# Will this change to a Trainium2 kernel pass its check?

The kernel runs 3 model parts in a row (gemma, jetmoe, whisper) on the 8 cores of one Trainium2 chip. It is written with Tile and Bass and kept as a source tree under src/, which a build step joins into one file. The check builds it, runs it in the instruction-level simulator with the race detector on, and compares the outputs with a reference. The source before the change passes.

## The change

~~~diff
--- a/src/common/plan.py
+++ b/src/common/plan.py
@@ -60,6 +60,7 @@
     "keep": _at(_GEMMA, "wd", 16384, 2048),
     "temp": _at(_GEMMA, "wd", 18432, 3584),
     "junk": _at(_GEMMA, "hid", 0, 4096),
+    "hs": _at(_GEMMA, "part0", 2048, 1408),
     "send": _at(_GEMMA, "work", 0, 8192),
     "dense_a": _at(_GEMMA, "hid", 0, 11264),
     "dense_b": _at(_GEMMA, "rows", 0, 11264),
@@ -121,7 +122,7 @@
         "outT": (1, 1, 7, 7),
         "all": tuple(range(N_BANKS)),
         "shared": (0, 0, 0, 7),
-        "shared_turned": (0, 0, 0, 6),
+        "shared_turned": 7,
         "shared_rows": 7,
         "gathered": 1,
         "cut": ({"vector": 0, "scalar": 1}, {"vector": 2, "scalar": 3}, {"vector": 4}, {"scalar": 5}),
--- a/src/gemma/order_mlp.py
+++ b/src/gemma/order_mlp.py
@@ -43,22 +43,26 @@
     for j in range(3):
         gate_up_wide(k, g, j, 3 * (g - 1) + j)
 def down_tile(k, t, hand_on, meanwhile=lambda: None):
-    chunks = partial(k, t)
+    chunks, last = partial(k, t), t == NT - 1
+    run(chunks, 1)
+    if t > 1:
+        share(k, t - 2, "z")
     run(chunks, 2)
+    meanwhile()
+    run(chunks, 1)
     if t > 1:
         output_columns(k, t - 2)
-    run(chunks, 1)
+    if last:
+        sum_parts(k, t - 1)
+    run(chunks)
+    if last:
+        share(k, t - 1, "z")
+    send_parts(k, t)
     if t > 1:
         hand_on(t - 2)
-    meanwhile()
-    run(chunks, 1)
-    if t:
+    if t and not last:
         sum_parts(k, t - 1)
-    run(chunks)
-    if t:
-        share(k, t - 1, "z")
-    send_parts(k, t)
 def end(k):
     k.ex_out.settle()
-    k.map.free("keep", "mine", "part0", "part1", "parts")
+    k.map.free("keep", "mine", "part1", "parts")
 
--- a/src/jetmoe/dispatch.py
+++ b/src/jetmoe/dispatch.py
@@ -33,15 +33,17 @@
     parts = [part[:, b : b + 1] for part in k.rs_parts]
     split(k.nc, *parts, k.rstd[:, b : b + 1])
     for n, part in enumerate(parts):
-        copy(k.nc, DVE, k.rs_wide[:, n, b], part.to_broadcast([P, P]))
+        copy(k.nc, DVE, k.rs_wide[b][:, n], part.to_broadcast([P, P]))
+def slot_scales_place(k):
+    return k.bank[6][:, 2 * STRIDE : 2 * STRIDE + CAP]
 def slot_scales(k, b):
-    out = k.bank[6][:, 2 * STRIDE : 2 * STRIDE + CAP]
+    out = slot_scales_place(k)
     for n in range(2):
         k.nc.tensor.matmul(
-            out, k.rs_wide[:, n, b], k.pick[:, b, :], start=False, stop=(b, n) == (TB - 1, 1), skip_group_check=True
+            out, k.rs_wide[b][:, n], k.pick[:, b, :], start=False, stop=(b, n) == (TB - 1, 1), skip_group_check=True
         )
-    if b == TB - 1:
-        copy(k.nc, DVE, k.slot_rstd[:], out)
+def take_slot_scales(k):
+    return copy(k.nc, DVE, k.slot_rstd[:], slot_scales_place(k))
 def evacuate_gathered(k):
     banks = k.bank[k.map.banks("gathered") :]
     for n, first in enumerate(range(0, ND, PER_BANK)):
--- a/src/jetmoe/order.py
+++ b/src/jetmoe/order.py
@@ -17,7 +17,7 @@
     window_starts,
 )
 from src.jetmoe.routed import Pipeline, gate_section, up_section, up_start_section
-from src.jetmoe.shared import shared_activate, shared_gather, shared_products, shared_rows_exchange, shared_turn
+from src.jetmoe.shared import shared_activate, shared_gather, shared_products, shared_rows_exchange
 def begin_ring(k):
     k.pieces, k.fed = weight_pieces(k.ins), 0
     place_ring(k)
@@ -55,9 +55,10 @@
 def begin_start(k):
     place_start(k)
     k.warm = Warm(k, make_zeros(k, "zeros"), lambda bank: k.bank[bank])
-    k.hs = {}
 def take_tile(k, b):
     gather_tile(k, b)
+    if b == TB - 1:
+        evacuate_gathered(k)
     sum_squares(k, b)
     keep_own_rows(k, b)
 def scale_tile(k, b):
@@ -68,22 +69,15 @@
     run(steps, 1)
     meanwhile()
     run(steps)
-    if b < TB - 1:
-        k.hs[b] = shared_activate(k, b)
-def turn_tile(k, b):
-    shared_turn(k, b, k.hs[b])
+    shared_activate(k, b)
 def last_tile(k):
-    b = TB - 1
-    for earlier in range(b):
+    for earlier in range(TB - 1):
         slot_scales(k, earlier)
     registers(k)
     last_bank(k)
-    take_tile(k, b)
-    scale_tile(k, b)
     k.tc.mark_branch_hint_location(FALL_BACK, "LikelyTaken", [PE, DVE, POOL])
-    share_tile(k, b)
-    evacuate_gathered(k)
-    slot_scales(k, b)
+    take_tile(k, TB - 1)
+    scale_tile(k, TB - 1)
     k.map.free("junk")
 FALL_BACK = "fall_back"
 def fall_back(k):
@@ -101,7 +95,7 @@
         arrival.wait()
     place_routed(k)
     up_section(k, k.p)
-    k.map.free("sg", "hs_all")
+    k.map.free("sg", "hs_all", "hs")
     place_send(k)
 def start_rows(k):
     down_start_section(k, k.p)
--- a/src/jetmoe/plan.py
+++ b/src/jetmoe/plan.py
@@ -48,9 +48,9 @@
     k.hsT = m.tile("rows", "hsT", [P, 2, T])
     k.s_send = m.tile("rows", "s_send", [P, TB, DSL])
     k.slot_rstd = m.tile("rows", "slot_rstd", [P, CAP], F32)
-    k.hs_last = m.tile("rows", "hs_last", [P, FSL])
-    k.sg_last = m.tile("rows", "sg_last", [P, FSL], F32)
-    k.rs_wide = m.tile("keep", "rs_wide", [P, 2, TB, P])
+    k.sg_shared = m.tile("rows", "sg_shared", [P, FSL], F32)
+    k.hs = [m.tile("hs", f"hs{b}", [P, FSL]) for b in range(TB)]
+    k.rs_wide = [m.tile("rows" if b == TB - 1 else "keep", f"rs_wide{b}", [P, 2, P]) for b in range(TB)]
     k.rs_parts = [m.tile("temp", name, [P, TB]) for name in ("rs_hi", "rs_lo")]
     k.junk = m.tile("junk", "junk", [P, D])
     k.bank = [m.bank("all", [P, 512], turn=i) for i in range(N_BANKS - 1)]
--- a/src/jetmoe/routed.py
+++ b/src/jetmoe/routed.py
@@ -4,10 +4,13 @@
 from src.jetmoe.config import (
     BLOCKS_PER_PIECE, CAP, HEAD, ND, NF, N_BANKS, N_GROUPS, N_PIECES, PER_BANK, SUMS, TB, UP_START,
 )
-from src.jetmoe.shared import shared_activate, shared_down_products, shared_turn, take_shared_rows
+from src.jetmoe.dispatch import slot_scales, take_slot_scales
+from src.jetmoe.shared import (
+    shared_activate, shared_down_products, shared_products, shared_turn, take_shared_rows, take_turned,
+)
 class Pipeline:
     def __init__(self, k):
-        for name in ("started", "descending", "tile3", "scaled", "gated", "weighed", "upped", "filled", "summed", "taken", "sent"):
+        for name in ("started", "descending", "tile3", "slots", "scaled", "gated", "weighed", "upped", "filled", "summed", "taken", "sent"):
             setattr(self, name, k.sems.one(name))
         for name in ("full", "cut", "turned", "rows"):
             setattr(self, name, k.sems.many(name, N_GROUPS))
@@ -44,13 +47,22 @@
     return [(j, f) for b in range(banks) for j in range(HEAD) for f in range(PER_BANK * b, min(PER_BANK * (b + 1), NF))]
 UP_STARTED = -(-UP_START * NF // BLOCKS_PER_PIECE)
 def gate_projection(k, p):
-    cut = 6 * PER_BANK
-    order = head(6) + [(j, f) for j in range(HEAD) for f in range(cut, NF)]
-    order += [(j, f) for j in range(HEAD, ND) for f in range(NF)]
-    def finish_shared():
-        shared_turn(k, TB - 1, k.hs_last, p)
-        k.nc.tensor.wait_ge(p.tile3, 4)
-    Projection(k, p, 0).run(order, {(0, cut): finish_shared})
+    cut, rows, wait = 6 * PER_BANK, HEAD + 2, k.nc.tensor.wait_ge
+    order = head(6) + [(j, f) for j in range(HEAD, rows) for f in range(cut)]
+    for fs in (range(cut, NF - 1), (NF - 1,)):
+        order += [(j, f) for j in range(rows) for f in fs]
+    order += [(j, f) for j in range(rows, ND) for f in range(NF)]
+    def last_tile():
+        slot_scales(k, TB - 1)
+        for _ in shared_products(k, TB - 1):
+            pass
+        k.last_shared.then_inc(p.tile3, 1)
+    def turn_all():
+        wait(p.tile3, 3)
+        shared_turn(k).then_inc(p.tile3, 1)
+    Projection(k, p, 0).run(
+        order, {(HEAD, 0): last_tile, (0, cut): turn_all, (0, NF - 1): lambda: wait(p.tile3, 5)}
+    )
 def up_projection_rest(k, p):
     for b in range(TB):
         j = UP_START + b
@@ -72,7 +84,8 @@
     for b, fs in gate_banks():
         n = fs.stop - fs.start
         src, sg, scale = SUMS.of_bank(k.bank[b], n), k.sg[:, fs, :], slot_scale(k, n)
-        step(nc.vector, [(p.filled, b + 1)], lambda: nc.vector.tensor_tensor(sg, src, scale, mult), p.scaled)
+        waits = [(p.slots, 1), (p.filled, b + 1)]
+        step(nc.vector, waits, lambda: nc.vector.tensor_tensor(sg, src, scale, mult), p.scaled)
         step(nc.scalar, [(p.scaled, b + 1)], lambda: nc.scalar.activation(sg, sg, AF.Silu), p.gated)
     for b, fs in gate_banks():
         sg, scale = k.sg[:, fs, :], slot_scale(k, fs.stop - fs.start)
@@ -85,12 +98,15 @@
 def gate_section(k, p):
     nc = k.nc
     slots = k.ring.holding(0, N_PIECES)
-    used = [k.hsT, k.hs_last, k.sg_last, k.rstd, k.const.ident, k.sg, k.hT, k.slot_rstd, *k.bank]
-    with critical(k, "gate", {(p.tile3, 4): used + slots}):
+    used = [k.hsT, *k.hs, k.sg_shared, k.rstd, k.const.ident, k.sg, k.hT, k.slot_rstd, *k.bank]
+    used += [k.rs_wide[-1], k.pick, k.ws, k.x_main, k.x_rest]
+    with critical(k, "gate", {(p.tile3, 5): used + slots}):
         k.shape_reg = nc.tensor.shape_register(0)
         nc.tensor.move_shape([k.shape_reg], [[(1, k.n_slots)]])
-        shared_activate(k, TB - 1, p)
         gate_projection(k, p)
+        step(nc.vector, [(p.tile3, 1)], lambda: take_slot_scales(k), p.slots)
+        shared_activate(k, TB - 1, p.tile3)
+        step(nc.scalar, [(p.tile3, 4)], lambda: take_turned(k), p.tile3)
         activate_gate(k, p)
 def up_start_section(k, p):
     wait = k.nc.tensor.wait_ge
--- a/src/jetmoe/shared.py
+++ b/src/jetmoe/shared.py
@@ -1,16 +1,20 @@
-from src.common.matmul import accumulate_in_steps, copy, turn
+from src.common.matmul import accumulate, copy, turn
 from src.common.steps import step
-from src.common.types import ACT, AF, ALU, BF16, F32, N_CORES, P, ts
-from src.jetmoe.config import DSL, FSA, FSB, FSJ, FSL, OWN, STRIDE, TB
+from src.common.types import ACT, AF, ALU, BF16, N_CORES, P, ts
+from src.jetmoe.config import DSL, FSA, FSB, FSJ, FSL, OWN, TB
 from src.jetmoe.dispatch import turned_blocks
 def shared_bank(k, b):
     return k.bank[k.map.banks("shared")[b]]
 def shared_products(k, b):
     out = shared_bank(k, b)[:, 0 : 2 * FSL].rearrange("p (n f) -> p n f", n=2)
-    yield from accumulate_in_steps(k.nc, out, [(x, k.ws[:, :, n, :]) for n, x in enumerate(turned_blocks(k, b))], (7,))
-def shared_activate(k, b, p=None):
+    pairs = [(x, k.ws[:, :, n, :]) for n, x in enumerate(turned_blocks(k, b))]
+    half = len(pairs) // 2
+    accumulate(k.nc, out, pairs[:half], last=False)
+    yield
+    k.last_shared = accumulate(k.nc, out, pairs[half:], first=False)
+def shared_activate(k, b, sem=None):
     nc, bank = k.nc, shared_bank(k, b)
-    rs = k.rstd[:, b : b + 1]
+    rs, sg, hs = k.rstd[:, b : b + 1], k.sg_shared, k.hs[b]
     def by_block(ap):
         return ap.rearrange("p (i j) -> p j i", j=FSJ)
     def activate():
@@ -18,23 +22,19 @@
     def multiply():
         out, up = hs[:].rearrange("p (j i) -> p j i", j=FSJ), by_block(bank[:, FSL : 2 * FSL])
         return nc.vector.scalar_tensor_tensor(out, up, rs, by_block(sg[:]), ALU.mult, ALU.mult)
-    sg = k.map.tile("temp", f"sg{b}", [P, FSL], F32) if p is None else k.sg_last
-    hs = k.map.tile("temp", f"hs{b}", [P, FSL], BF16) if p is None else k.hs_last
-    sem = p and p.tile3
-    step(nc.scalar, [], activate, sem)
-    step(nc.vector, [(sem, 1)] if p else [], multiply, sem)
-    return hs
-def turned_place(k, b):
-    bank, at = k.map.banks("shared_turned")[b], 2 * (STRIDE + 2 if b == TB - 1 else 512 - P)
-    return k.bank[bank][:].bitcast(BF16)[:, at : at + 2 * P]
-def shared_turn(k, b, hs, p=None):
-    nc, tb, sem = k.nc, turned_place(k, b), p and p.tile3
-    moves = [(tb[:, 0:P], hs[:, 0:FSA]), (tb[0:FSB, P : 2 * P], hs[:, FSA:FSL])]
-    def copies():
-        copy(nc, ACT, k.hsT[:, 0, ts(b, P)], tb[:, 0:P])
-        return copy(nc, ACT, k.hsT[0:FSB, 1, ts(b, P)], tb[0:FSB, P : 2 * P])
-    step(nc.tensor, [(sem, 2)] if p else [], lambda: turn(nc, k.const.ident, moves), sem)
-    step(nc.scalar, [(sem, 3)] if p else [], copies, sem)
+    step(nc.scalar, [(sem, 1)] if sem else [], activate, sem)
+    step(nc.vector, [(sem, 2)] if sem else [], multiply, sem)
+def turned_places(k):
+    bank = k.bank[k.map.banks("shared_turned")][:].bitcast(BF16).rearrange("p (a b q) -> p a b q", a=2, b=TB)
+    return bank[:, 0], bank[0:FSB, 1]
+def shared_turn(k):
+    for place, f in zip(turned_places(k), (slice(0, FSA), slice(FSA, FSL))):
+        last = turn(k.nc, k.const.ident, [(place[:, b, :], hs[:, f]) for b, hs in enumerate(k.hs)])
+    return last
+def take_turned(k):
+    for a, (place, rows) in enumerate(zip(turned_places(k), (FSA, FSB))):
+        last = copy(k.nc, ACT, k.hsT[0:rows, a, :].rearrange("p (b q) -> p b q", b=TB), place)
+    return last
 def shared_gather(k):
     nj = P // 16
     return [
--- a/src/schedule.py
+++ b/src/schedule.py
@@ -12,7 +12,7 @@
 from src.jetmoe.loads import load_gates
 from src.jetmoe.order import (
     begin_ring, begin_start, end, fall_back, feed, finish_batch, first_part, fourth_part, last_tile, projections, rows,
-    scale_tile, second_part, share_tile, start_rows, take_tile, third_part, turn_tile,
+    scale_tile, second_part, share_tile, start_rows, take_tile, third_part,
 )
 from src.jetmoe.plan import place_gates, place_x as place_x_jetmoe
 from src.whisper.config import D as D_WHISPER
@@ -47,24 +47,22 @@
     third_part(j)
     down_tile(g, 3, hand_on, lambda: fourth_part(j))
     g.map.free("wd", "hid")
+    g.ex_out.release(g.part[0])
+    g.map.free("part0")
     begin_start(j)
     take_tile(j, 0)
-    take_tile(j, 1)
-    output_columns(g, 2)
     scale_tile(j, 0)
     share_tile(j, 0)
+    output_columns(g, 2)
+    take_tile(j, 1)
     hand_on(2)
     scale_tile(j, 1)
-    share_tile(j, 1)
-    turn_tile(j, 0)
     sum_parts(g, 3)
-    turn_tile(j, 1)
-    share(g, 3, "z")
+    share_tile(j, 1, lambda: share(g, 3, "z"))
     take_tile(j, 2)
     output_columns(g, 3)
     scale_tile(j, 2)
     share_tile(j, 2, lambda: hand_on(3))
-    turn_tile(j, 2)
     feed(j, 10, g.ex_out.last_send)
     last_tile(j)
     end_gemma(g)
~~~

## Review

The diff adds a region "hs" at part0 offset 2048 with length 1408 in src/common/plan.py and moves "shared_turned" to bank 7. Which other regions of the same file lie in part0, wd, rows and work?

~~~text
$ cat -n src/common/plan.py | sed -n '20,99p'
20	        "h2": 18432,
21	        "wr": 9216,
22	        "w0": 24576,
23	        "w1": 24576,
24	        "w2": 24576,
25	        "work": 22400,
26	        "keep": 4288,
27	        "gates": 256,
28	    },
29	)
30	_ALL = {"const": (_end(_GEMMA, "gates"), 1568)}
31	def _at(spans, name, offset, size):
32	    return (spans[name][0] + offset, size)
33	_GEMMA |= {
34	    "wd": (0, 41472),
35	    "hid": (41472, 9216),
36	    "part0": (50688, 4608),
37	    "parts": _at(_GEMMA, "h2", 0, 9216),
38	    "part1": _at(_GEMMA, "h2", 9216, 4608),
39	    "rows": _at(_GEMMA, "w2", 0, 18432),
40	    "mine": _at(_GEMMA, "w2", 18432, 4736),
41	}
42	def _slots(*places):
43	    spans = [_at(_GEMMA, name, offset + 8192 * i, 8192) for name, offset, count in places for i in range(count)]
44	    return {f"slot{i}": span for i, span in enumerate(spans)}
45	_JETMOE = {
46	    **_slots(("mixT", 0, 3), ("w0", 0, 3), ("w1", 0, 1), ("wr", 0, 1), ("wd", 0, 3)),
47	    "xT": _at(_GEMMA, "w1", 8192, 16384),
48	    "xrest": _at(_GEMMA, "mixT", 24576, 2048),
49	    "shared": _at(_GEMMA, "work", 0, 16896),
50	    "early": _at(_GEMMA, "work", 16896, 5504),
51	    "gates": _GEMMA["gates"],
52	    "route": _at(_GEMMA, "h2", 13824, 4512),
53	    "zeros": _at(_GEMMA, "wr", 8192, 1024),
54	    "routed": _at(_GEMMA, "w1", 8192, 16384),
55	    "rows": (24576, 16256),
56	    "hs_all": _at(_GEMMA, "hid", 0, 11264),
57	    "arrive": _at(_GEMMA, "h2", 0, 8192),
58	    "near": _at(_GEMMA, "h2", 8192, 10240),
59	    "sg": _at(_GEMMA, "rows", 0, 14784),
60	    "keep": _at(_GEMMA, "wd", 16384, 2048),
61	    "temp": _at(_GEMMA, "wd", 18432, 3584),
62	    "junk": _at(_GEMMA, "hid", 0, 4096),
63	    "send": _at(_GEMMA, "work", 0, 8192),
64	    "dense_a": _at(_GEMMA, "hid", 0, 11264),
65	    "dense_b": _at(_GEMMA, "rows", 0, 11264),
66	    "dense_w": _GEMMA["h2"],
67	}
68	_WHISPER = {
69	    "x": _at(_GEMMA, "mine", 3584, 2560),
70	    "load1": _at(_JETMOE, "sg", 0, 18432),
71	    "load2": _JETMOE["hs_all"],
72	    "load3": _at(_JETMOE, "shared", 8192, 8704),
73	    "keep": _GEMMA["keep"],
74	    "temp": _at(_GEMMA, "mine", 0, 3584),
75	    "w_mid": _at(_JETMOE, "slot0", 0, 17408),
76	    "small": _at(_JETMOE, "slot0", 17408, 8192),
77	    "w_up": _at(_JETMOE, "slot3", 0, 18432),
78	    "land2": _at(_JETMOE, "slot3", 18432, 6144),
79	    "w_down": _at(_JETMOE, "slot6", 0, 15872),
80	    "land": _at(_JETMOE, "slot6", 15872, 8704),
81	    "memT": _at(_JETMOE, "slot8", 0, 15360),
82	    "kv": _at(_JETMOE, "slot8", 15360, 8448),
83	    "kv_in": _at(_JETMOE, "slot7", 0, 6912),
84	    "residual": _JETMOE["early"],
85	    "late1": _at(_JETMOE, "rows", 0, 12288),
86	    "residual2": _at(_JETMOE, "rows", 12288, 3968),
87	    "late2": _JETMOE["arrive"],
88	}
89	PLAN = {"all": _ALL, "gemma": _GEMMA, "jetmoe": _JETMOE, "whisper": _WHISPER}
90	BANKS = {
91	    "gemma": {
92	        "xT": (0, 1, 6),
93	        "k": 2,
94	        "v": 3,
95	        "q": (4, 5),
96	        "rot": 7,
97	        "scores": 6,
98	        "pT": 1,
99	        "mix": 7,
~~~

In src/common/plan.py part0 is (50688, 4608), so hs is 52736 to 54144; hs_all and dense_a are 41472 to 52736 and end where hs starts. The rows region is 24576 to 40832, keep is 16384 to 18432. The jetmoe bank entries lay further down. From the hunk of src/jetmoe/plan.py: which tiles lie in rows, keep, temp and hs?

~~~text
$ cat -n src/jetmoe/plan.py | sed -n '1,80p'
1	from src.common.arena import Space
2	from src.common.ring import Ring
3	from src.common.types import BF16, F32, I32, N_CORES, P
4	from src.jetmoe.config import (
5	    BATCHES, CAP, D, DSL, E, FSJ, FSL, IN_SBUF, ND, NF, N_BANKS, OWN, PIECE, RING, T, TB, batch_width,
6	)
7	def place_gates(k):
8	    k.gates = k.map.tile("gates", "gates", [P, TB, E])
9	    k.gT16 = k.map.tile("gates", "gT16", [P, ND])
10	    k.g_own16, k.g_own = (
11	        [k.map.tile("gates", f"g_{part}{n}", [rows, 2], dtype) for part, rows in (("main", P), ("rest", 16))]
12	        for n, dtype in enumerate((BF16, F32))
13	    )
14	def place_x(k):
15	    k.x_main = k.map.tile("xT", "x_main", [P, TB, N_CORES, 2, P])
16	    k.x_rest = k.map.tile("xrest", "x_rest", [P, TB, 2, P])
17	def place_early(k):
18	    m: Space = k.map
19	    k.ws = m.tile("shared", "ws", [P, 2, ND, FSL])
20	    k.wsd = m.tile("shared", "wsd", [P, FSJ, DSL])
21	    k.gates_own = m.tile("early", "gates_own", [OWN, E])
22	    k.lower = m.tile("early", "lower", [P, P])
23	    k.iota1 = m.tile("early", "iota1", [P, CAP], F32)
24	    k.before = m.tile("early", "before", [P, E + 1])
25	    k.pair = m.tile("early", "pair", [P, OWN])
26	    k.is_mine = m.tile("early", "is_mine", [P, E], F32)
27	    k.total = m.tile("early", "total", [P, E])
28	    k.gT = m.tile("early", "gT", [P, ND], F32)
29	    k.pos1 = m.tile("early", "pos1", [P, TB, E], F32)
30	    k.pick = m.tile("early", "pick", [P, TB, CAP])
31	    k.starts = m.tile("early", "starts", [1, E + 1], I32)
32	    k.weigh = m.tile("early", "weigh", [P, 2, OWN])
33	    k.groups = m.tile("early", "groups", [P, N_CORES + 1])
34	    k.limit = m.tile("early", "limit", [N_CORES + 1, 1], F32)
35	    k.flag = m.tile("early", "flag", [1, 1], I32)
36	    k.ssq = m.tile("early", "ssq", [P, TB], F32)
37	    k.rstd = m.tile("early", "rstd", [P, TB], F32)
38	    k.x_send = [(m.tile("early", f"x_send{i}", [P, 2, P]), m.tile("early", f"xr_send{i}", [16, 2, P])) for i in range(2)]
39	def place_ring(k):
40	    k.ring = Ring(k.sems, RING)
41	def add_slots(k, end):
42	    for n in range(len(k.ring.slots), end):
43	        k.ring.slots.append(k.map.tile(f"slot{n}", f"slot{n}", [P, PIECE]))
44	def place_start(k):
45	    m = k.map
46	    k.sx = m.tile("rows", "sx", [P, D])
47	    k.hT = m.tile("rows", "hT", [P, ND, CAP])
48	    k.hsT = m.tile("rows", "hsT", [P, 2, T])
49	    k.s_send = m.tile("rows", "s_send", [P, TB, DSL])
50	    k.slot_rstd = m.tile("rows", "slot_rstd", [P, CAP], F32)
51	    k.hs_last = m.tile("rows", "hs_last", [P, FSL])
52	    k.sg_last = m.tile("rows", "sg_last", [P, FSL], F32)
53	    k.rs_wide = m.tile("keep", "rs_wide", [P, 2, TB, P])
54	    k.rs_parts = [m.tile("temp", name, [P, TB]) for name in ("rs_hi", "rs_lo")]
55	    k.junk = m.tile("junk", "junk", [P, D])
56	    k.bank = [m.bank("all", [P, 512], turn=i) for i in range(N_BANKS - 1)]
57	def last_bank(k):
58	    k.bank.append(k.map.bank("all", [P, 512], turn=N_BANKS - 1))
59	def place_experts(k):
60	    m = k.map
61	    k.hs_all = m.tile("hs_all", "hs_all", [P, FSJ, T])
62	    k.y_recv = [m.tile("arrive", f"y_recv{i}", [P, 2, batch_width(i)]) for i in range(len(BATCHES))]
63	    k.near, k.far = [], []
64	    for i, in_sbuf in enumerate(IN_SBUF):
65	        n, rows = batch_width(i), T - in_sbuf * OWN
66	        k.near.append(m.tile("near", f"near{i}", [P, in_sbuf // 2, n]))
67	        k.far.append([k.nc.dram_tensor(f"far{i}", [rows, n], k.near[i].dtype)] if rows else [])
68	    k.sg = m.tile("sg", "sg", [P, NF, CAP], F32)
69	def place_routed(k):
70	    k.map.free("xT", "xrest")
71	    k.hid = k.map.tile("routed", "hid", [P, NF, CAP])
72	    k.yw = k.map.tile("routed", "yw", [P, ND, 2, N_CORES, 16])
73	def place_send(k):
74	    k.map.free("shared")
75	    k.y_send = [k.map.tile("send", f"y_send{i}", [P, 2, batch_width(i)]) for i in range(len(BATCHES))]
76	def open_exchange(k, *hand_over):
77	    landing = [k.hs_all, k.sx[0:OWN, :], *k.y_recv, *k.near, *(far for fars in k.far for far in fars), *hand_over]
78	    k.ex = k.net.open(landing, sends=3 + 2 * len(BATCHES) + len(hand_over) * 2, lanes=7)
~~~

From the hunk on begin_start and the schedule: in what order do src/jetmoe/order.py functions place, free and use tiles?

~~~text
$ cat -n src/jetmoe/order.py | sed -n '20,99p'
20	from src.jetmoe.shared import shared_activate, shared_gather, shared_products, shared_rows_exchange, shared_turn
21	def begin_ring(k):
22	    k.pieces, k.fed = weight_pieces(k.ins), 0
23	    place_ring(k)
24	def feed(k, end, after=None):
25	    add_slots(k, min(end, RING))
26	    load_ring(k, k.fed, end, after)
27	    k.fed = end
28	def first_part(k):
29	    place_early(k)
30	    load_shared(k)
31	    load_own_gates(k)
32	    rest = by_core(k, PE, k.nc.tensor, {"rest_at": lambda r: MAIN if r < N_CORES - 1 else 0})
33	    k.rest_at = rest["rest_at"]
34	    k.nc.scalar.preload_act_table(AF.Silu)
35	    make_tables(k)
36	    overflow_limits(k)
37	    count_routed(k)
38	def second_part(k):
39	    number_slots(k)
40	    pick_mine(k)
41	    owner_totals(k)
42	def third_part(k):
43	    window_starts(k)
44	    owned_products(k)
45	    overflow_counts(k)
46	    owned_positions(k)
47	    weigh_rows(k)
48	def fourth_part(k):
49	    overflow_flag(k)
50	    weigh_turn(k)
51	def registers(k):
52	    load_slots_in_use(k)
53	    load_flag(k)
54	    k.map.free("route")
55	def begin_start(k):
56	    place_start(k)
57	    k.warm = Warm(k, make_zeros(k, "zeros"), lambda bank: k.bank[bank])
58	    k.hs = {}
59	def take_tile(k, b):
60	    gather_tile(k, b)
61	    sum_squares(k, b)
62	    keep_own_rows(k, b)
63	def scale_tile(k, b):
64	    norm_scale(k, b)
65	    slot_scales_prepare(k, b)
66	def share_tile(k, b, meanwhile=lambda: None):
67	    steps = shared_products(k, b)
68	    run(steps, 1)
69	    meanwhile()
70	    run(steps)
71	    if b < TB - 1:
72	        k.hs[b] = shared_activate(k, b)
73	def turn_tile(k, b):
74	    shared_turn(k, b, k.hs[b])
75	def last_tile(k):
76	    b = TB - 1
77	    for earlier in range(b):
78	        slot_scales(k, earlier)
79	    registers(k)
80	    last_bank(k)
81	    take_tile(k, b)
82	    scale_tile(k, b)
83	    k.tc.mark_branch_hint_location(FALL_BACK, "LikelyTaken", [PE, DVE, POOL])
84	    share_tile(k, b)
85	    evacuate_gathered(k)
86	    slot_scales(k, b)
87	    k.map.free("junk")
88	FALL_BACK = "fall_back"
89	def fall_back(k):
90	    with k.tc.If(k.overflows > 0, label=FALL_BACK):
91	        dense(k)
92	def projections(k, *hand_over):
93	    place_experts(k)
94	    k.p = Pipeline(k)
95	    open_exchange(k, *hand_over)
96	    gate_section(k, k.p)
97	    arrivals = shared_gather(k)
98	    up_start_section(k, k.p)
99	    load_window_starts(k)
~~~

The printed part of src/common/plan.py gives part0 (50688, 4608) as a region of the gemma plan. From the hunk of src/schedule.py: what does the schedule do around the early free of part0 and around last_tile, the projections and the end?

~~~text
$ cat -n src/schedule.py | sed -n '24,100p'
24	def gemma(g, j):
25	    attention_half(g)
26	    place_gates(j)
27	    load_gates(j)
28	    first_units(g)
29	    begin_ring(j)
30	    feed(j, 6)
31	    other_units(g, 1)
32	    g.map.free("w1")
33	    feed(j, 7)
34	    other_units(g, 2)
35	def gemma_to_jetmoe(g, j):
36	    place_x_jetmoe(j)
37	    place_output(g, j.x_main, j.x_rest)
38	    j.x = in_place(g.out_all, D_JETMOE)
39	    def hand_on(t):
40	        input_columns(j, g.ex_out, t, g.x1[:, t, :])
41	    first_part(j)
42	    feed(j, 8)
43	    down_tile(g, 0, hand_on)
44	    down_tile(g, 1, hand_on)
45	    second_part(j)
46	    down_tile(g, 2, hand_on)
47	    third_part(j)
48	    down_tile(g, 3, hand_on, lambda: fourth_part(j))
49	    g.map.free("wd", "hid")
50	    begin_start(j)
51	    take_tile(j, 0)
52	    take_tile(j, 1)
53	    output_columns(g, 2)
54	    scale_tile(j, 0)
55	    share_tile(j, 0)
56	    hand_on(2)
57	    scale_tile(j, 1)
58	    share_tile(j, 1)
59	    turn_tile(j, 0)
60	    sum_parts(g, 3)
61	    turn_tile(j, 1)
62	    share(g, 3, "z")
63	    take_tile(j, 2)
64	    output_columns(g, 3)
65	    scale_tile(j, 2)
66	    share_tile(j, 2, lambda: hand_on(3))
67	    turn_tile(j, 2)
68	    feed(j, 10, g.ex_out.last_send)
69	    last_tile(j)
70	    end_gemma(g)
71	def jetmoe(g, j, w):
72	    for t in range(NT):
73	        store_gemma(g, t)
74	    g.map.free("rows")
75	    fall_back(j)
76	    j.map.free("keep", "temp")
77	    feed(j, len(j.pieces) - LATE)
78	    place_x(w)
79	    projections(j, w.x_landing)
80	def jetmoe_to_whisper(j, w):
81	    def hand_on(k, i):
82	        cols = batch_columns(i)
83	        n = min(cols.stop, D_WHISPER) - cols.start
84	        if n > 0:
85	            to_everyone(k.ex, w.x_landing, slice(cols.start, cols.start + n), k.near[i][0:OWN:TB, 0, 0:n])
86	    place_first(w)
87	    load_first(w)
88	    start_rows(j)
89	    feed(j, len(j.pieces))
90	    rows(j)
91	    place_middle(w)
92	    w.warm = Warm(w, j.warm.zeros)
93	    before_x(w)
94	    for i in range(len(BATCHES)):
95	        finish_batch(j, i, hand_on)
96	    end(j)
97	def whisper(j, w):
98	    open_exchange(w)
99	    place_small(w)
100	    place_late(w)
~~~

The printed part of src/common/plan.py gives part0 and part1 as separate regions. From the hunk of src/gemma/order_mlp.py: what do end, down_tile and the functions next to them place, release and free, and in what order did the old loop run?

~~~text
$ cat -n src/gemma/order_mlp.py | sed -n '1,66p'
1	from src.common.order import run
2	from src.gemma.config import NT
3	from src.gemma.down import output_columns, partial, send_parts, sum_parts
4	from src.gemma.loads import load_down, load_gate_up
5	from src.gemma.mlp import gate_up, gate_up_wide
6	from src.gemma.oproj import mlp_input, mlp_scale, residual, share
7	from src.gemma.plan import place_hidden
8	def first_units(k):
9	    place_hidden(k)
10	    load_down(k)
11	    s0, s1, s2, s3 = (mlp_scale(k, t) for t in range(NT))
12	    u0, u1, u2, u3 = (gate_up(k, t) for t in range(NT))
13	    run(u0, 1)
14	    share(k, 2, "x")
15	    mlp_input(k, 2)
16	    run(u0, 1)
17	    residual(k, 3)
18	    run(u0, 1)
19	    run(s0, 1)
20	    share(k, 3, "x")
21	    mlp_input(k, 3)
22	    run(u1, 1)
23	    run(s0)
24	    run(u0)
25	    run(u1, 1)
26	    run(s1, 1)
27	    run(u1, 1)
28	    run(s1)
29	    run(u1)
30	    run(u2, 3)
31	    run(s2, 1)
32	    k.ex.settle()
33	    load_gate_up(k, 2, None)
34	    run(u3, 1)
35	    run(s2)
36	    run(u2)
37	    run(s3, 1)
38	    run(u3, 2)
39	    run(s3)
40	    run(u3)
41	    k.map.free("w0")
42	def other_units(k, g):
43	    for j in range(3):
44	        gate_up_wide(k, g, j, 3 * (g - 1) + j)
45	def down_tile(k, t, hand_on, meanwhile=lambda: None):
46	    chunks = partial(k, t)
47	    run(chunks, 2)
48	    if t > 1:
49	        output_columns(k, t - 2)
50	    run(chunks, 1)
51	    if t > 1:
52	        hand_on(t - 2)
53	    meanwhile()
54	    run(chunks, 1)
55	    if t:
56	        sum_parts(k, t - 1)
57	    run(chunks)
58	    if t:
59	        share(k, t - 1, "z")
60	    send_parts(k, t)
61	def end(k):
62	    k.ex_out.settle()
63	    k.map.free("keep", "mine", "part0", "part1", "parts")
~~~

The rows, keep and hs tiles are set in place_start, lines 44 to 56; gemma's end settles ex_out at line 62 before it frees part0 at line 63, which the change moves earlier. From the calls send_parts, sum_parts and output_columns in the hunk of down_tile: which part buffer, landing and exchange operation does each tile use?

~~~text
$ cat -n src/gemma/down.py | sed -n '1,80p'
1	from src.common.exchange import slots
2	from src.common.handover import store_on_root
3	from src.common.matmul import accumulate, copy, scaled_sum
4	from src.common.norms import square_sum
5	from src.common.types import ACT, ALU, DVE, N_CORES, P, ts
6	from src.gemma.config import COLS, D, NF, ROOT_D
7	from src.gemma.oproj import scale
8	CHUNKS = [slice(at, min(at + 512, D)) for at in range(0, D, 512)]
9	def partial(k, t):
10	    nc, part = k.nc, k.part[t % 2]
11	    k.ex_out.release(part)
12	    flat = part[:].rearrange("p s c -> p (s c)")
13	    for n, cols in enumerate(CHUNKS):
14	        ps = k.map.bank("y2", [P, cols.stop - cols.start], turn=len(CHUNKS) * t + n)
15	        pairs = [(k.hid[i // 3][:, i % 3, ts(t, P)], k.w_down[i][:, cols]) for i in range(NF)]
16	        accumulate(nc, ps[:], pairs)
17	        copy(nc, (DVE, ACT)[n % 2], flat[:, cols], ps[:])
18	        yield
19	def send_parts(k, t):
20	    k.ex_out.everyone(k.parts[t % 2][:], k.part[t % 2][:], rearrange="R p S c -> S p R c").wait()
21	def sum_parts(k, t):
22	    nc, y = k.nc, k.map.bank("y2_sum", [P, COLS], turn=t)
23	    accumulate(nc, y[:], [(k.const.ident[:], k.parts[t % 2][:, r, :]) for r in range(N_CORES)])
24	    square_sum(nc, y[:], k.mine[t][:, 2:3], k.junk[:], ROOT_D)
25	    nc.vector.tensor_tensor(out=k.y2[t % 2][:], in0=y[:], in1=k.g_m2[:], op=ALU.mult)
26	def output_columns(k, t):
27	    own = k.x1[:, t, :]
28	    scaled_sum(k.nc, own, k.y2[t % 2][:], scale(k, t, "z"), own)
29	    k.ex_out.everyone(k.out_all[t][:], own, **slots(1)).wait()
30	def store(k, t):
31	    rows = k.out[P * t : P * t + P, :]
32	    store_on_root(k, {ACT: [(rows, k.out_all[t][:].rearrange("p r c -> p (r c)"))]})
~~~

The diff shows slot_scales and the gate section as users of k.bank, and order.py shows that fall_back calls dense(k). From the hunk of gate_projection: how does Projection run order and its hooks, and which banks does it start?

~~~text
$ cat -n src/jetmoe/routed.py | sed -n '1,80p'
1	from src.common.ring import Blocks, Signals
2	from src.common.steps import critical, step
3	from src.common.types import AF, ALU, P
4	from src.jetmoe.config import (
5	    BLOCKS_PER_PIECE, CAP, HEAD, ND, NF, N_BANKS, N_GROUPS, N_PIECES, PER_BANK, SUMS, TB, UP_START,
6	)
7	from src.jetmoe.shared import shared_activate, shared_down_products, shared_turn, take_shared_rows
8	class Pipeline:
9	    def __init__(self, k):
10	        for name in ("started", "descending", "tile3", "scaled", "gated", "weighed", "upped", "filled", "summed", "taken", "sent"):
11	            setattr(self, name, k.sems.one(name))
12	        for name in ("full", "cut", "turned", "rows"):
13	            setattr(self, name, k.sems.many(name, N_GROUPS))
14	        self.freed = k.ring.freed
15	        self.signal = Signals()
16	def slots_matmul(k, out, lhsT, rhs, first, **how):
17	    if first:
18	        return k.nc.tensor.matmul(out, lhsT, rhs, skip_group_check=True, **how)
19	    reg = k.shape_reg
20	    return k.nc.tensor.matmul(
21	        out.shape_from_register(reg), lhsT, rhs.shape_from_register(reg), skip_group_check=True, **how
22	    )
23	class Projection:
24	    def __init__(self, k, p, phase):
25	        self.k, self.p, self.phase = k, p, phase
26	        self.blocks = Blocks(k.ring, k.nc.tensor, phase * N_PIECES, N_PIECES, BLOCKS_PER_PIECE)
27	    def run(self, order, before=()):
28	        k, p, phase = self.k, self.p, self.phase
29	        before = dict(before)
30	        for j, f in order:
31	            w = self.blocks.at(j * NF + f, P)
32	            before.pop((j, f), lambda: None)()
33	            b, slot = divmod(f, PER_BANK)
34	            mm = slots_matmul(
35	                k, SUMS.one(k.bank, f), w, k.hT[:, j, :],
36	                first=j == 0, start=j == 0 and slot == 0, stop=j == ND - 1,
37	            )
38	            sems = [p.started] if (phase, j, f) == (1, 0, 0) else []
39	            if j == ND - 1 and (slot == PER_BANK - 1 or f == NF - 1):
40	                sems.append(p.filled)
41	            p.signal(mm, *sems, *self.blocks.used(j * NF + f))
42	        assert not before
43	def head(banks):
44	    return [(j, f) for b in range(banks) for j in range(HEAD) for f in range(PER_BANK * b, min(PER_BANK * (b + 1), NF))]
45	UP_STARTED = -(-UP_START * NF // BLOCKS_PER_PIECE)
46	def gate_projection(k, p):
47	    cut = 6 * PER_BANK
48	    order = head(6) + [(j, f) for j in range(HEAD) for f in range(cut, NF)]
49	    order += [(j, f) for j in range(HEAD, ND) for f in range(NF)]
50	    def finish_shared():
51	        shared_turn(k, TB - 1, k.hs_last, p)
52	        k.nc.tensor.wait_ge(p.tile3, 4)
53	    Projection(k, p, 0).run(order, {(0, cut): finish_shared})
54	def up_projection_rest(k, p):
55	    for b in range(TB):
56	        j = UP_START + b
57	        p.up.run([(j, f) for f in range(NF - 1)])
58	        if b:
59	            k.nc.tensor.wait_ge(p.sent, b)
60	        p.up.run([(j, NF - 1)])
61	        shared_down_products(k, p, b)
62	    j = UP_START + TB
63	    p.up.run([(j, f) for f in range(NF)], {(j, NF - 1): lambda: k.nc.tensor.wait_ge(p.sent, TB)})
64	    p.up.run([(j, f) for j in range(UP_START + TB + 1, ND) for f in range(NF)])
65	def gate_banks():
66	    for b in range(N_BANKS):
67	        yield b, slice(PER_BANK * b, min(PER_BANK * (b + 1), NF))
68	def slot_scale(k, n):
69	    return k.slot_rstd[:].rearrange("p (f s) -> p f s", f=1).to_broadcast([P, n, CAP])
70	def activate_gate(k, p):
71	    nc, mult = k.nc, ALU.mult
72	    for b, fs in gate_banks():
73	        n = fs.stop - fs.start
74	        src, sg, scale = SUMS.of_bank(k.bank[b], n), k.sg[:, fs, :], slot_scale(k, n)
75	        step(nc.vector, [(p.filled, b + 1)], lambda: nc.vector.tensor_tensor(sg, src, scale, mult), p.scaled)
76	        step(nc.scalar, [(p.scaled, b + 1)], lambda: nc.scalar.activation(sg, sg, AF.Silu), p.gated)
77	    for b, fs in gate_banks():
78	        sg, scale = k.sg[:, fs, :], slot_scale(k, fs.stop - fs.start)
79	        step(nc.vector, [(p.gated, b + 1)], lambda: nc.vector.tensor_tensor(sg, sg, scale, mult), p.weighed)
80	def multiply_up(k, p):
~~~

The schedule calls fall_back after last_tile, so the change leaves scales and shared work of the last tile open across it. From the call dense(k) and the names NF, HEAD, SUMS, release and critical in the diff: where are they defined, with which values?

~~~text
$ grep -rnE '^(NF|ND|HEAD|UP_START|RING|N_PIECES|PER_BANK|STRIDE|BLOCKS_PER_PIECE|N_BANKS|CAP|SUMS|TB|FSL|FSA|PIECE|N_GROUPS|DSL|LATE|D|NF, .*|.*(BLOCKS_PER_PIECE|PER_BANK|STRIDE).*) = |^ *def (dense|release|settle|critical|holding|free|turn|accumulate|accumulate_in_steps|open_exchange|step|of_bank|place)\(' src
src/jetmoe/config.py:5:TB = T // P
src/jetmoe/config.py:6:D = 2048
src/jetmoe/config.py:7:ND = D // P
src/jetmoe/config.py:13:NF = F // P
src/jetmoe/config.py:15:FSL = FS // N_CORES
src/jetmoe/config.py:18:DSL = D // N_CORES
src/jetmoe/config.py:22:CAP = 168
src/jetmoe/config.py:24:STRIDE = 170
src/jetmoe/config.py:25:PER_BANK = 3
src/jetmoe/config.py:26:SUMS = Accumulators(PER_BANK, CAP, STRIDE)
src/jetmoe/config.py:27:N_BANKS = 8
src/jetmoe/config.py:29:PIECE = 2 * UNIT
src/jetmoe/config.py:30:N_PIECES = ND * F // PIECE
src/jetmoe/config.py:31:BLOCKS_PER_PIECE = PIECE // P
src/jetmoe/config.py:32:RING = 11
src/jetmoe/config.py:33:LATE = 5
src/jetmoe/config.py:34:UP_START = 10
src/jetmoe/config.py:35:HEAD = 4
src/jetmoe/config.py:37:N_GROUPS = len(GROUPS)
src/jetmoe/overflow.py:73:def dense(k):
src/jetmoe/plan.py:76:def open_exchange(k, *hand_over):
src/jetmoe/combine.py:59:    def place(rank):
src/whisper/config.py:3:D = 1280
src/whisper/config.py:7:NF = 6
src/whisper/plan.py:86:def open_exchange(k):
src/gemma/config.py:4:D = 2304
src/gemma/config.py:10:NF = FC // P
src/gemma/config.py:14:CAP = 50.0
src/common/arena.py:44:    def free(self, *regions):
src/common/order.py:47:    def settle(self):
src/common/plan.py:3:N_BANKS = 8
src/common/steps.py:2:def critical(k, name, done):
src/common/steps.py:4:def step(engine, waits, issue, raises=None):
src/common/ring.py:26:    def holding(self, first, end):
src/common/matmul.py:2:def accumulate(nc, out, pairs, first=True, last=True):
src/common/matmul.py:6:def accumulate_in_steps(nc, out, pairs, cuts):
src/common/matmul.py:25:def turn(nc, ident, moves):
src/common/matmul.py:45:    def of_bank(self, bank, count):
src/common/exchange.py:5:RING = 42
src/common/exchange.py:102:    def release(self, tile):
(42 lines in all)
~~~

send_parts and sum_parts alternate parts[t % 2], and partial alternates part[t % 2] after ex_out.release. Except in the last down_tile, the change sums tile t - 1 after send_parts(t), so a peer's tile 2 rows could overwrite parts[0] too early. From release and everyone: how do sends wait for the source tile?

~~~text
$ cat -n src/common/exchange.py | sed -n '50,128p'
50	            self.block = None
51	    def _lane(self):
52	        if self.ledger:
53	            return self.lanes[0]
54	        lane = self.lanes.pop(0)
55	        self.lanes.append(lane)
56	        while any(u[0] is lane for u in self.unread):
57	            self._settle_oldest()
58	        return lane
59	    def everyone(self, dst, src, tracked=False, **pattern):
60	        slot, how = self.arrivals.pop(0), {}
61	        if not tracked:
62	            lane = how["local_sem"] = self._lane()
63	            self.unread.append((lane, self.nc.gpsimd.remote_dma_broadcast_local_sem_inc, [src]))
64	        count = self.cc.remote_dma_broadcast_einops(dst, src, remote_sem=slot, **how, **pattern)
65	        self._sent()
66	        return Arrival(self, slot, count, [dst])
67	    def both(self, piece):
68	        return self.swap(lambda parity: [(flip, [piece(parity)]) for flip in (1, 0)])
69	    def swap(self, moves):
70	        slot, lane, topology = self.arrivals.pop(0), self._lane(), self.net.topology
71	        for arm, rank in topology.arms(POOL):
72	            chosen, transfers = moves(rank % 2), []
73	            for n, (flip, pieces) in enumerate(chosen):
74	                peer = topology.peer(arm, rank ^ flip).pa
75	                to = [([src], [bass.Dst(dst, rid=peer.rid, pnc=peer.pnc, write_sem=slot.sem)]) for dst, src in pieces]
76	                mask = topology.share(arm, rank ^ flip, n, len(chosen))
77	                copy = dict(pieces=to, alu_op=bass.HOSTGEN_ALU_COPY)
78	                transfers.append(bass.RemoteDMATransfer(dma_engine_mask=mask, **copy))
79	            self.cc.remote_dma_fused(transfers, local_sem=lane)
80	        every = [piece for parity in range(2) for _, pieces in moves(parity) for piece in pieces]
81	        self._sent()
82	        self.unread.append((lane, EVERY_PAIR, [src for _, src in every]))
83	        return Arrival(self, slot, EVERY_PAIR, [dst for dst, _ in every])
84	    def root(self, place, src, landing, tracked=False, settle=False):
85	        slot, lane, topology = self.arrivals.pop(0), None if tracked else self._lane(), self.net.topology
86	        self.unread_by_root += [] if tracked else [(lane, src)]
87	        for arm, rank in topology.arms(POOL):
88	            if not rank:
89	                self.cc.wait_inc(slot, topology.root_increments, acquire=landing)
90	                continue
91	            root, mask = topology.peer(arm, 0).pa, topology.engines(arm, 0)
92	            how = {} if tracked else {"local_sem": lane}
93	            self.cc.remote_dma(
94	                place(rank), src, remote_sem=slot, pid=root.pnc, routing_id=root.rid, dma_engine_mask=mask, **how
95	            )
96	            for sent_on, source in self.unread_by_root if settle else ():
97	                self.cc.wait_inc(sent_on, mask.bit_count(), acquire_for_writing=[source])
98	        self._sent()
99	    def _settle_oldest(self):
100	        lane, count, sources = self.unread.pop(0)
101	        self.cc.wait_inc(lane, count, acquire_for_writing=sources, block_collective=True)
102	    def release(self, tile):
103	        name = tile[:].tensor.name
104	        while any(src.tensor.name == name for u in self.unread for src in u[2]):
105	            self._settle_oldest()
106	    def settle(self):
107	        if self.ledger:
108	            total, sources = sum(u[1] for u in self.unread), [src for u in self.unread for src in u[2]]
109	            self.unread = [(self.lanes[0], total, sources)]
110	        while self.unread:
111	            self._settle_oldest()
~~~

Projection starts a bank at j 0 and slot 0, and its blocks come from Blocks with freed signals; in the new order 0..5 of j run before the rest. The open hazards are early landing in parts, bank 6 and 7 overwrites, ring counts, tile3 counts, and fall_back between scales. From dense(k) in fall_back: which banks, regions and tiles does dense use?

~~~text
$ cat -n src/jetmoe/overflow.py | sed -n '30,108p'
30	    k.nc.vector.tensor_scalar(k.flag[:], place, 1.0, None, ALU.min)
31	def load_flag(k):
32	    (k.overflows,) = load_values(k, k.flag[0:1, 0:1], [PE, DVE, ACT, POOL, SP], 0, 1, "counts are not negative")
33	CHUNK = 256
34	HALF = NF // 2
35	def dense_scales(k, scratch):
36	    nc, tile = k.nc, k.map.tile
37	    mine = tile("dense_w", "dense_mine", [P, TB, E], F32)
38	    sel = k.is_mine[:].rearrange("p (b e) -> p b e", b=1)
39	    nc.vector.tensor_tensor(mine[:], k.gates[:], sel.to_broadcast([P, TB, E]), ALU.mult)
40	    weight = tile("temp", "dense_weight", [P, TB], F32)
41	    nc.vector.tensor_reduce(weight[:], mine[:], AX, ALU.add)
42	    wide = tile("dense_w", "dense_rstd", [P, T], F32)
43	    for b in range(TB):
44	        diagonal(k, scratch, k.rstd[:, b : b + 1])
45	        sum_rows(k, k.bank[0][:, ts(b, P)], scratch)
46	    copy(nc, DVE, wide[:], k.bank[0][:])
47	    return weight, wide
48	def dense_hidden(k, wide, hid):
49	    nc, tile, x = k.nc, k.map.tile, turned_blocks(k, slice(0, TB))
50	    w = [tile("dense_w", f"dense_{name}", [P, ND, P]) for name in ("gate", "up")]
51	    act, up = (tile("dense_w", name, [P, T], F32) for name in ("dense_act", "dense_mult"))
52	    for f in range(NF):
53	        for n, name in enumerate(("w_gate", "w_up")):
54	            for dst, src in turned_rows(w[n], k.ins[name][0][:, ts(f, P)], step=1):
55	                nc.gpsimd.dma_start(out=dst, in_=src)
56	            out = k.bank[n][:].rearrange("p (b q) -> p b q", b=TB)
57	            accumulate(nc, out, [(w[n][:, j, :], x[j]) for j in range(ND)])
58	        out = hid[f // HALF][:, f % HALF, :]
59	        gated(nc, AF.Silu, out, k.bank[0][:], k.bank[1][:], wide[:], (act[:], act[:], up[:]))
60	def dense_down(k, weight, hid, part):
61	    nc, tile = k.nc, k.map.tile
62	    w = tile("dense_w", "dense_down", [P, NF, CHUNK])
63	    rows = [tile("dense_w", f"dense_rows{n}", [P, CHUNK], F32) for n in range(2)]
64	    place = part[:, :].rearrange("(q b) d -> b q d", b=TB)
65	    for c in range(0, D, CHUNK):
66	        src = k.ins["w_down"][:, :, :].rearrange("o (fb p) d -> p (o fb) d", p=P)[:, :, c : c + CHUNK]
67	        nc.gpsimd.dma_start(out=w[:], in_=src)
68	        for b in range(TB):
69	            ps = k.bank[2 + b % 2][:, 0:CHUNK]
70	            accumulate(nc, ps, [(hid[f // HALF][:, f % HALF, ts(b, P)], w[:, f, :]) for f in range(NF)])
71	            nc.vector.tensor_scalar(rows[b % 2][:], ps, weight[:, b : b + 1], None, ALU.mult)
72	            nc.gpsimd.dma_start(out=place[b, :, c : c + CHUNK], in_=rows[b % 2][:])
73	def dense(k):
74	    nc, m = k.nc, k.map
75	    part = nc.dram_tensor("dense_part", [T, D], F32)
76	    mine = nc.dram_tensor("dense_mine_rows", [OWN, D], F32)
77	    hid = [m.tile(region, region, [P, HALF, T], BF16) for region in ("dense_a", "dense_b")]
78	    weight, wide = dense_scales(k, m.tile("dense_w", "dense_diag", [P, P], F32)[:])
79	    dense_hidden(k, wide, hid)
80	    m.free("dense_w")
81	    dense_down(k, weight, hid, part)
82	    m.free("dense_w")
83	    k.net.sum_to_owners(part[:, :], mine[:, :])
84	    own = m.tile("dense_w", "dense_own", [P, D], F32)
85	    nc.gpsimd.dma_start(out=own[OWN:P, :], in_=mine[:, :])
86	    sx = k.sx[OWN:P, :]
87	    nc.vector.tensor_tensor(sx, sx, own[OWN:P, :], ALU.add)
88	    nc.vector.memset(k.weigh[:], 0.0)
89	    m.free("dense_w", "dense_a", "dense_b")
~~~

The grep put Ring.holding at src/common/ring.py:26 and RING at 11. From Blocks in Projection: do at and used rely on the order of blocks, in arrival waits and freed counts?

~~~text
$ cat -n src/common/ring.py | sed -n '1,75p'
1	from dataclasses import dataclass
2	@dataclass
3	class Feed:
4	    ring: "Ring"
5	    first: int
6	    sources: list
7	    def listed(self):
8	        return self.ring.holding(self.first, self.first + len(self.sources))
9	    def load(self, sync):
10	        ring = self.ring
11	        for i, (src, shape) in enumerate(self.sources, self.first):
12	            if i >= ring.count:
13	                sync.wait_ge(ring.freed, i - ring.count + 1)
14	            size = 1
15	            for extent in shape:
16	                size *= extent
17	            dst = ring.slots[i % ring.count][:, 0:size]
18	            if len(shape) == 2:
19	                dst = dst.rearrange("p (a d) -> p a d", a=shape[0])
20	            sync.dma_start(out=dst, in_=src).then_inc(ring.fed[i % ring.count], 16)
21	class Ring:
22	    def __init__(self, sems, count):
23	        self.count, self.slots = count, []
24	        self.fed = sems.many("fed", count)
25	        self.freed = sems.one("freed")
26	    def holding(self, first, end):
27	        return [self.slots[i % self.count] for i in range(first, min(end, first + self.count))]
28	    def feed(self, first, sources):
29	        return Feed(self, first, sources)
30	    def take(self, engine, i):
31	        engine.wait_ge(self.fed[i % self.count], 16 * (i // self.count + 1))
32	        return self.slots[i % self.count]
33	class Signals:
34	    def __init__(self):
35	        self.owed = []
36	    def __call__(self, instruction, *sems):
37	        queue = [*self.owed, *sems]
38	        if queue:
39	            instruction.then_inc(queue[0], 1)
40	        self.owed = queue[1:]
41	class Blocks:
42	    def __init__(self, ring, engine, first, count, per_piece):
43	        self.ring, self.engine, self.first, self.per_piece = ring, engine, first, per_piece
44	        self.left, self.pieces = [per_piece] * count, []
45	    def at(self, n, width):
46	        i, at = divmod(n, self.per_piece)
47	        while len(self.pieces) <= i:
48	            self.pieces.append(self.ring.take(self.engine, self.first + len(self.pieces)))
49	        return self.pieces[i][:, at * width : (at + 1) * width]
50	    def used(self, n):
51	        i = n // self.per_piece
52	        self.left[i] -= 1
53	        return [] if self.left[i] else [self.ring.freed]
~~~

Blocks.at waits pieces in rising order and used gives freed at a piece's last block; dense takes banks 0 to 3, so bank 6 stays. The printed part of exchange.py did not show Arrival.wait. From everyone, tile3, y2_sum and part0 in earlier lines: who uses bank 7 and tile3?

~~~text
$ grep -rnE 'everyone\(.*(mine|sq|"|tot|k\.[a-z]+\[t|slots)|def (share|scale|wait|_sent|turn|accumulate|one|many)\(|return last|wait_inc\(.*self|k\.mine\b|"mine"|"y2|"part0"|"shared_turned"|\.tile3, [0-9]|transpose|return mm|gathered"|"hs"' src
src/jetmoe/dispatch.py:25:    return SUMS.one(k.bank[k.map.banks("gathered") :], j)
src/jetmoe/dispatch.py:46:    banks = k.bank[k.map.banks("gathered") :]
src/jetmoe/down.py:64:            mm = nc.tensor.transpose(tb[:, ts(a, P)], k.yw[:, first + a, u].rearrange("p s r -> p (s r)"), ident[:])
src/jetmoe/route.py:54:    mine = k.map.tile("route", "mine", [P, TB], F32)
src/jetmoe/shared.py:28:    bank, at = k.map.banks("shared_turned")[b], 2 * (STRIDE + 2 if b == TB - 1 else 512 - P)
src/jetmoe/shared.py:64:    k.ex.everyone(sx, k.s_send[:], tracked=True, rearrange="R (S i) b f -> S (i b) R f").wait()
src/jetmoe/routed.py:52:        k.nc.tensor.wait_ge(p.tile3, 4)
src/jetmoe/routed.py:89:    with critical(k, "gate", {(p.tile3, 4): used + slots}):
src/whisper/cross_attn.py:61:def cross_transpose(k, j, g):
src/whisper/cross_attn.py:105:    k.ex.everyone(k.CO[:], k.cmixO[:], **slots(1)).wait()
src/whisper/cross_attn.py:106:    k.ex.everyone(k.CM[:], k.cmixC[:], **slots(1)).wait()
src/whisper/cross_kv.py:6:def transpose(k, f, half):
src/whisper/cross_kv.py:70:            units[f"T{f}{n}"] = transpose(k, f, n)
src/whisper/order.py:8:    cross_spread, cross_transpose, fold_cq, spread_cq, swap_cq,
src/whisper/order.py:11:from src.whisper.layer_norm import ln1_normalize, ln1_transpose
src/whisper/order.py:18:    evacuate_qk, evacuate_v, gather_mix_c, gather_mix_o, project_qkv, self_mix_c, self_mix_o, self_mix_transpose,
src/whisper/order.py:19:    self_scores, self_softmax, self_transposes, self_transposes_c, swap_c,
src/whisper/order.py:33:    ln1_transpose(k)
src/whisper/order.py:44:    self_transposes(k)
src/whisper/order.py:53:    self_mix_transpose(k, (0, 1))
src/whisper/order.py:58:    self_transposes_c(k)
src/whisper/order.py:64:    self_mix_transpose(k, (2,))
src/whisper/order.py:118:        cross_transpose(k, j, g)
src/whisper/self_attn.py:17:def self_transposes(k):
src/whisper/self_attn.py:19:def self_transposes_c(k):
src/whisper/self_attn.py:41:def self_mix_transpose(k, heads):
src/whisper/self_attn.py:54:    k.ex.everyone(k.MO[:], k.mixO[:], **slots(1)).wait()
src/whisper/self_attn.py:56:    k.ex.everyone(k.MC[:], k.mixC[:], repeat="R (s q) t -> S (R s) q t", sizes=dict(s=16, q=2)).wait()
src/whisper/layer_norm.py:20:def ln1_transpose(k):
src/gemma/order_mlp.py:63:    k.map.free("keep", "mine", "part0", "part1", "parts")
src/gemma/down.py:14:        ps = k.map.bank("y2", [P, cols.stop - cols.start], turn=len(CHUNKS) * t + n)
src/gemma/down.py:20:    k.ex_out.everyone(k.parts[t % 2][:], k.part[t % 2][:], rearrange="R p S c -> S p R c").wait()
src/gemma/down.py:22:    nc, y = k.nc, k.map.bank("y2_sum", [P, COLS], turn=t)
src/gemma/down.py:24:    square_sum(nc, y[:], k.mine[t][:, 2:3], k.junk[:], ROOT_D)
src/gemma/down.py:29:    k.ex_out.everyone(k.out_all[t][:], own, **slots(1)).wait()
src/gemma/order_attention.py:10:    rotate_k, transpose_x,
src/gemma/order_attention.py:29:    transpose_x(k, 0, range(3), DVE)
src/gemma/order_attention.py:32:    transpose_x(k, 1, (0, 1), DVE)
src/gemma/order_attention.py:33:    transpose_x(k, 1, (2,), ACT)
src/gemma/order_attention.py:41:    transpose_x(k, 2, (0, 1), DVE)
(76 lines in all)
~~~

The last grep was cut at 40 of 76 lines: it gave both old tile3 sites in routed.py and placed the gathered sums from a bank entry on, but no body of share, turn or Arrival.wait. Those three stay open. The memory, bank and count hazards look closed on printed lines, the ring hazard if NF is 22. Does the changed kernel pass the check?

## Verdict

1. The change delays the last tile's shared work and slot scales into the gate section, turns four hs tiles in bank 7, frees part0 early and reorders down_tile.
2. Memory: hs starts at 50688 + 2048 = 52736, where hs_all and dense_a end (41472 + 11264). release(part[0]) waits for unread sends before the free (exchange.py:102-105). rs_wide3 is in rows, so freeing keep spares it.
3. fall_back: dense uses banks 0 to 3 (overflow.py:45-70), so the partial scales in bank 6 stay; the gathered banks are evacuated earlier.
4. tile3: PE 1, ACT 2, DVE 3, PE 4, ACT 5, each step waiting for the one before. The DVE reads bank 6 before its multiply; PE waits for 3 before (0, 18) and for 5 before (0, 21), the start of bank 7.
5. Ring: at takes pieces in rising order, and pieces 0 to 3 end at (0,21), (1,21), (3,21) and (4,21) if NF is 22, so freed counts keep their order (ring.py:45-53).
6. Heaviest risk: a peer's tile 2 landing in parts[0] before sum_parts(0). Old order: share(1) before send_parts(2). New order: share(0), whose value needs sum_parts(0), precedes it; share(1) and share(2) precede send_parts(3).
7. Open, since not read: share's landing and arrival wait, turn's flags, the semaphore budget. Each likely holds, so the kernel likely passes.

Forecast: passes.

## The check

~~~text
tile_stack_gemma_jetmoe_whisper.py: 50 modules, 3271 lines
Relative error of output 0 in the simulator: 7.934e-03
Relative error of output 1 in the simulator: 8.977e-03
Relative error of output 2 in the simulator: 1.011e-02
1 passed
~~~

## What the pass rests on

The check passed: the changed kernel passes. The wait of PE for tile3 at 5 before block (0, NF - 1) looks like the guard of bank 7. From gate_projection in the diff: what exactly stands in the changed lines around that wait, and do later steps of the gate section read bank 7 or wait for tile3?

~~~text
$ cat -n src/jetmoe/routed.py | sed -n '46,125p'
46	def head(banks):
47	    return [(j, f) for b in range(banks) for j in range(HEAD) for f in range(PER_BANK * b, min(PER_BANK * (b + 1), NF))]
48	UP_STARTED = -(-UP_START * NF // BLOCKS_PER_PIECE)
49	def gate_projection(k, p):
50	    cut, rows, wait = 6 * PER_BANK, HEAD + 2, k.nc.tensor.wait_ge
51	    order = head(6) + [(j, f) for j in range(HEAD, rows) for f in range(cut)]
52	    for fs in (range(cut, NF - 1), (NF - 1,)):
53	        order += [(j, f) for j in range(rows) for f in fs]
54	    order += [(j, f) for j in range(rows, ND) for f in range(NF)]
55	    def last_tile():
56	        slot_scales(k, TB - 1)
57	        for _ in shared_products(k, TB - 1):
58	            pass
59	        k.last_shared.then_inc(p.tile3, 1)
60	    def turn_all():
61	        wait(p.tile3, 3)
62	        shared_turn(k).then_inc(p.tile3, 1)
63	    Projection(k, p, 0).run(
64	        order, {(HEAD, 0): last_tile, (0, cut): turn_all, (0, NF - 1): lambda: wait(p.tile3, 5)}
65	    )
66	def up_projection_rest(k, p):
67	    for b in range(TB):
68	        j = UP_START + b
69	        p.up.run([(j, f) for f in range(NF - 1)])
70	        if b:
71	            k.nc.tensor.wait_ge(p.sent, b)
72	        p.up.run([(j, NF - 1)])
73	        shared_down_products(k, p, b)
74	    j = UP_START + TB
75	    p.up.run([(j, f) for f in range(NF)], {(j, NF - 1): lambda: k.nc.tensor.wait_ge(p.sent, TB)})
76	    p.up.run([(j, f) for j in range(UP_START + TB + 1, ND) for f in range(NF)])
77	def gate_banks():
78	    for b in range(N_BANKS):
79	        yield b, slice(PER_BANK * b, min(PER_BANK * (b + 1), NF))
80	def slot_scale(k, n):
81	    return k.slot_rstd[:].rearrange("p (f s) -> p f s", f=1).to_broadcast([P, n, CAP])
82	def activate_gate(k, p):
83	    nc, mult = k.nc, ALU.mult
84	    for b, fs in gate_banks():
85	        n = fs.stop - fs.start
86	        src, sg, scale = SUMS.of_bank(k.bank[b], n), k.sg[:, fs, :], slot_scale(k, n)
87	        waits = [(p.slots, 1), (p.filled, b + 1)]
88	        step(nc.vector, waits, lambda: nc.vector.tensor_tensor(sg, src, scale, mult), p.scaled)
89	        step(nc.scalar, [(p.scaled, b + 1)], lambda: nc.scalar.activation(sg, sg, AF.Silu), p.gated)
90	    for b, fs in gate_banks():
91	        sg, scale = k.sg[:, fs, :], slot_scale(k, fs.stop - fs.start)
92	        step(nc.vector, [(p.gated, b + 1)], lambda: nc.vector.tensor_tensor(sg, sg, scale, mult), p.weighed)
93	def multiply_up(k, p):
94	    for b, fs in gate_banks():
95	        src, dst, sg = SUMS.of_bank(k.bank[b], fs.stop - fs.start), k.hid[:, fs, :], k.sg[:, fs, :]
96	        waits = [(p.weighed, b + 1), (p.filled, N_BANKS + b + 1)]
97	        step(k.nc.vector, waits, lambda: k.nc.vector.tensor_tensor(dst, src, sg, ALU.mult), p.upped)
98	def gate_section(k, p):
99	    nc = k.nc
100	    slots = k.ring.holding(0, N_PIECES)
101	    used = [k.hsT, *k.hs, k.sg_shared, k.rstd, k.const.ident, k.sg, k.hT, k.slot_rstd, *k.bank]
102	    used += [k.rs_wide[-1], k.pick, k.ws, k.x_main, k.x_rest]
103	    with critical(k, "gate", {(p.tile3, 5): used + slots}):
104	        k.shape_reg = nc.tensor.shape_register(0)
105	        nc.tensor.move_shape([k.shape_reg], [[(1, k.n_slots)]])
106	        gate_projection(k, p)
107	        step(nc.vector, [(p.tile3, 1)], lambda: take_slot_scales(k), p.slots)
108	        shared_activate(k, TB - 1, p.tile3)
109	        step(nc.scalar, [(p.tile3, 4)], lambda: take_turned(k), p.tile3)
110	        activate_gate(k, p)
111	def up_start_section(k, p):
112	    wait = k.nc.tensor.wait_ge
113	    freed = {(0, PER_BANK * b): lambda b=b: wait(p.scaled, b + 1) for b in range(N_BANKS)}
114	    slots = k.ring.holding(N_PIECES, N_PIECES + UP_STARTED)
115	    with critical(k, "up_start", {(p.started, 1): [k.hT, *k.bank, *slots]}):
116	        p.up = Projection(k, p, 1)
117	        p.up.run(head(N_BANKS) + [(j, f) for j in range(HEAD, UP_START) for f in range(NF)], freed)
118	def up_section(k, p):
119	    slots = k.ring.holding(N_PIECES + UP_STARTED - 1, 2 * N_PIECES)
120	    done = {
121	        (p.sent, TB): [k.s_send, k.hs_all, k.wsd],
122	        (p.summed, TB): [k.hid, k.warm.zeros, *k.bank, *slots],
123	        (p.upped, N_BANKS): [k.sg, k.hT],
124	    }
125	    with critical(k, "up", done):
~~~

The check passed, so the diff's bank 7 order holds. From turned_places and take_turned in the diff: which bytes of bank 7 does ACT still read when block (0, NF - 1) would start without the wait?

~~~text
$ cat -n src/jetmoe/shared.py | sed -n '1,40p'
1	from src.common.matmul import accumulate, copy, turn
2	from src.common.steps import step
3	from src.common.types import ACT, AF, ALU, BF16, N_CORES, P, ts
4	from src.jetmoe.config import DSL, FSA, FSB, FSJ, FSL, OWN, TB
5	from src.jetmoe.dispatch import turned_blocks
6	def shared_bank(k, b):
7	    return k.bank[k.map.banks("shared")[b]]
8	def shared_products(k, b):
9	    out = shared_bank(k, b)[:, 0 : 2 * FSL].rearrange("p (n f) -> p n f", n=2)
10	    pairs = [(x, k.ws[:, :, n, :]) for n, x in enumerate(turned_blocks(k, b))]
11	    half = len(pairs) // 2
12	    accumulate(k.nc, out, pairs[:half], last=False)
13	    yield
14	    k.last_shared = accumulate(k.nc, out, pairs[half:], first=False)
15	def shared_activate(k, b, sem=None):
16	    nc, bank = k.nc, shared_bank(k, b)
17	    rs, sg, hs = k.rstd[:, b : b + 1], k.sg_shared, k.hs[b]
18	    def by_block(ap):
19	        return ap.rearrange("p (i j) -> p j i", j=FSJ)
20	    def activate():
21	        return nc.scalar.activation(sg[:], bank[:, 0:FSL], AF.Silu, scale=rs)
22	    def multiply():
23	        out, up = hs[:].rearrange("p (j i) -> p j i", j=FSJ), by_block(bank[:, FSL : 2 * FSL])
24	        return nc.vector.scalar_tensor_tensor(out, up, rs, by_block(sg[:]), ALU.mult, ALU.mult)
25	    step(nc.scalar, [(sem, 1)] if sem else [], activate, sem)
26	    step(nc.vector, [(sem, 2)] if sem else [], multiply, sem)
27	def turned_places(k):
28	    bank = k.bank[k.map.banks("shared_turned")][:].bitcast(BF16).rearrange("p (a b q) -> p a b q", a=2, b=TB)
29	    return bank[:, 0], bank[0:FSB, 1]
30	def shared_turn(k):
31	    for place, f in zip(turned_places(k), (slice(0, FSA), slice(FSA, FSL))):
32	        last = turn(k.nc, k.const.ident, [(place[:, b, :], hs[:, f]) for b, hs in enumerate(k.hs)])
33	    return last
34	def take_turned(k):
35	    for a, (place, rows) in enumerate(zip(turned_places(k), (FSA, FSB))):
36	        last = copy(k.nc, ACT, k.hsT[0:rows, a, :].rearrange("p (b q) -> p b q", b=TB), place)
37	    return last
38	def shared_gather(k):
39	    nj = P // 16
40	    return [
~~~

The check passed, and turn and SUMS stayed unread in the review. From the grep that put turn at src/common/matmul.py:25 and of_bank at line 45: where in a bank does SUMS.one place the sum of block NF - 1, and what does turn return?

~~~text
$ cat -n src/common/matmul.py | sed -n '1,55p'
1	from src.common.types import ACT, AF, ALU, BF16, DVE
2	def accumulate(nc, out, pairs, first=True, last=True):
3	    for i, (lhsT, rhs) in enumerate(pairs):
4	        mm = nc.tensor.matmul(out, lhsT, rhs, start=first and i == 0, stop=last and i == len(pairs) - 1)
5	    return mm
6	def accumulate_in_steps(nc, out, pairs, cuts):
7	    for i, (lhsT, rhs) in enumerate(pairs):
8	        nc.tensor.matmul(out, lhsT, rhs, start=i == 0, stop=i == len(pairs) - 1)
9	        if i in cuts:
10	            yield
11	def product(nc, out, lhsT, rhs, **how):
12	    return nc.tensor.matmul(out, lhsT, rhs, start=True, stop=True, **how)
13	def copy(nc, engine, out, in_):
14	    return nc.vector.tensor_copy(out, in_) if engine == DVE else nc.scalar.copy(out=out, in_=in_)
15	def affine(nc, engine, out, in_, gain, bias=None):
16	    if engine == ACT and bias is None:
17	        return nc.scalar.mul(out, in_, gain)
18	    if engine == ACT:
19	        return nc.scalar.activation(out=out, in_=in_, func=AF.Identity, scale=gain, bias=bias)
20	    if bias is None:
21	        return nc.vector.tensor_scalar_mul(out, in_, gain)
22	    return nc.vector.tensor_scalar(out=out, in0=in_, scalar1=gain, scalar2=bias, op0=ALU.mult, op1=ALU.add)
23	def scaled_sum(nc, out, in_, scalar, addend):
24	    return nc.vector.scalar_tensor_tensor(out=out, in0=in_, scalar=scalar, in1=addend, op0=ALU.mult, op1=ALU.add)
25	def turn(nc, ident, moves):
26	    for dst, src in moves:
27	        n = src.shape[0]
28	        last = nc.tensor.transpose(dst, src, ident[0:n, 0:n])
29	    return last
30	def evacuate_scaled(nc, engine, moves, gain):
31	    for dst, src, n in moves:
32	        last = affine(nc, engine, dst, src, gain[:, n : n + 1])
33	    return last
34	def turn_out(k, bank, engine, dst, blocks, dtype=BF16):
35	    p, n = blocks[0].shape
36	    ps = k.map.bank(bank, [n, len(blocks), p], dtype)
37	    turn(k.nc, k.const.ident, [(ps[:, i, :], block) for i, block in enumerate(blocks)])
38	    return copy(k.nc, engine, dst, ps[:].rearrange("n b p -> n (b p)") if len(dst.shape) == 2 else ps[:])
39	class Accumulators:
40	    def __init__(self, per_bank, width, stride):
41	        self.per_bank, self.width, self.stride = per_bank, width, stride
42	    def one(self, banks, n):
43	        at = (n % self.per_bank) * self.stride
44	        return banks[n // self.per_bank][:, at : at + self.width]
45	    def of_bank(self, bank, count):
46	        sums = bank[:, 0 : count * self.stride].rearrange("p (a s) -> p a s", s=self.stride)
47	        return sums[:, :, 0 : self.width]
~~~

Turned rows of half a = 0 fill the first 512 BF16 columns of bank 7, SUMS.one puts block NF - 1 at its first CAP columns, and turn returns its last transpose. The gate section reads the turned rows on ACT after tile3 is 4. Does removing PE's wait for tile3 at 5 make a data race on bank 7?

PE turns the four hs tiles into bank 7 and raises tile3 to 4; ACT then copies them to hsT and raises it to 5. PE's wait for 5 before block (0, NF - 1) guards these reads, because that block writes columns 0 to 167 of the same bank, where the turned rows of half a = 0 fill 256 F32 columns. Without it the six rows of blocks in bank 6 only delay PE and nothing orders its write after ACT's read, so the race detector should report a data race.

~~~diff
--- a/src/jetmoe/routed.py
+++ b/src/jetmoe/routed.py
@@ -61,7 +61,7 @@
         wait(p.tile3, 3)
         shared_turn(k).then_inc(p.tile3, 1)
     Projection(k, p, 0).run(
-        order, {(HEAD, 0): last_tile, (0, cut): turn_all, (0, NF - 1): lambda: wait(p.tile3, 5)}
+        order, {(HEAD, 0): last_tile, (0, cut): turn_all}
     )
 def up_projection_rest(k, p):
     for b in range(TB):
~~~

Data race: the race detector should report a RaceCondition between the PE matmul of block (0, NF - 1) that writes bank 7 and the ACT copy in take_turned that reads it, in the gate section.

~~~text
tile_stack_gemma_jetmoe_whisper.py: 50 modules, 3271 lines
E   concourse.bass_interp.WorkerRaceCondition: Worker process crashed during simulation: 1 (exit code 1), 2 (exit code 1), 3 (exit code 1), 4 (exit code 1), 6 (exit code 1), 7 (exit code 1), 8 (exit code 1)
E   Worker 1 raised bass_rust.PsumBankConflict: PSUM bank conflict (core 0): PE WRITE(jetmoe_all_137_4426) and the earlier Activation READ(jetmoe_all_137_4426) both use PSUM bank 7, partitions 0-31, and nothing orders them: the earlier instruction is Activation instruction #118 and engine PE is only synchronized with Activation instructions through #116. Two engines may not access one 2048-byte PSUM bank within the same 32-partition quadrant at the same time, reads included and whether or not their bytes overlap (here partitions 0-47 on Activation and 0-127 on PE): the bank is one single-ported RAM per partition and the hardware does not arbitrate. On trn2 the NEFF runs to completion and NRT reports TRAINIUM_NC_ERROR_TYPE_PSUM_COLLISION (NRT_EXEC_COMPLETED_WITH_ERR, code 1004), a colliding read can return corrupted data and a colliding Activation or DVE write is mostly dropped; measured for every pairing of a PE write, an Activation read or write and a DVE read or write in one block, clean across quadrants and across banks. Order the two with a semaphore wait, or put them on differen
E   Prior Instruction I-7175 : ACT TensorCopy out=[dt.bfloat16@jetmoe_hsT_3804_set+512:[[1024, 48], [1, 512]]] in=[dt.bfloat16@jetmoe_all_137_4426_set+512:[[1024, 48], [1, 512]]]  update:S[tile3]++1 layer=timed_kernel
E   Current Instruction I-6935 :  PE Matmult out=[dt.float32@jetmoe_all_137_4426_set:[[512, 128], [1, 168]]] in=[dt.bfloat16@jetmoe_hT_3803_set:[[2688, 128], [1, 168]], dt.bfloat16@jetmoe_slot0_2299_set+2688:[[4096, 128], [1, 128]]] start_tensor_calc=True stop_tensor_calc=False tile_size=(128, 128) tile_position=(0, 0)  update:S[freed]++1 layer=timed_kernel
E   Prior READ AP: PhysicalAccessPattern(ap=[[1024, 48], [1, 512]], offset=512, dtype=dt.bfloat16, dynamic_ap_info=None, memref='jetmoe_all_137_4426', memsetref='jetmoe_all_137_4426_set', shape_register=None, bass_ap=None)
E   Current WRITE AP: PhysicalAccessPattern(ap=[[512, 128], [1, 168]], offset=0, dtype=dt.float32, dynamic_ap_info=None, memref='jetmoe_all_137_4426', memsetref='jetmoe_all_137_4426_set', shape_register=None, bass_ap=None)
E   Prior Instruction Traceback:
E     File "test_sim_stack_gemma_jetmoe_whisper.py", line 1161, in test_tile_stack_gemma_jetmoe_whisper
E       _rtest()
E     File "test_sim_stack_gemma_jetmoe_whisper.py", line 867, in test_tile_stack_gemma_jetmoe_whisper
E       _ret = tile_stack_gemma_jetmoe_whisper_kernel(tc, ins, outs)
E     File "src/main.py:17, in tile_stack_gemma_jetmoe_whisper_kernel
E       schedule__run_program(*layers)
E     File "src/schedule.py:111, in schedule__run_program
E       schedule__jetmoe(g, j, w)
E     File "src/schedule.py:77, in schedule__jetmoe
E       jetmoe_order__projections(j, w.x_landing)
E     File "src/jetmoe/order.py:90, in jetmoe_order__projections
E       jetmoe_routed__gate_section(k, k.p)
E     File "src/jetmoe/routed.py:109, in jetmoe_routed__gate_section
E       common_steps__step(nc.scalar, [(p.tile3, 4)], lambda: jetmoe_shared__take_turned(k), p.tile3)
E     File "src/common/steps.py:7, in common_steps__step
E       done = issue()
E     File "src/jetmoe/routed.py:109, in <lambda>
E       common_steps__step(nc.scalar, [(p.tile3, 4)], lambda: jetmoe_shared__take_turned(k), p.tile3)
E     File "src/jetmoe/shared.py:36, in jetmoe_shared__take_turned
E       last = common_matmul__copy(k.nc, common_types__ACT, k.hsT[0:rows, a, :].rearrange("p (b q) -> p b q", b=jetmoe_config__TB), place)
E     File "src/common/matmul.py:14, in common_matmul__copy
E       return nc.vector.tensor_copy(out, in_) if engine == common_types__DVE else nc.scalar.copy(out=out, in_=in_)
E   Current Instruction Traceback:
E     File "test_sim_stack_gemma_jetmoe_whisper.py", line 1161, in test_tile_stack_gemma_jetmoe_whisper
E       _rtest()
E     File "test_sim_stack_gemma_jetmoe_whisper.py", line 867, in test_tile_stack_gemma_jetmoe_whisper
E       _ret = tile_stack_gemma_jetmoe_whisper_kernel(tc, ins, outs)
E     File "src/main.py:17, in tile_stack_gemma_jetmoe_whisper_kernel
E       schedule__run_program(*layers)
E     File "src/schedule.py:111, in schedule__run_program
E       schedule__jetmoe(g, j, w)
E     File "src/schedule.py:77, in schedule__jetmoe
E       jetmoe_order__projections(j, w.x_landing)
...
E       mm = jetmoe_routed__slots_matmul(
E     File "src/jetmoe/routed.py:21, in jetmoe_routed__slots_matmul
E       return k.nc.tensor.matmul(out, lhsT, rhs, skip_group_check=True, **how)
E   (The other workers' errors are in this exception's `raised`, and on stderr.)
1 failed
~~~

## Why

In src/jetmoe/routed.py, PE waits for tile3 at 5 before block (0, NF - 1) writes bank 7; ACT's step with take_turned, which copies the turned rows of that bank to hsT, raises tile3 to 5. With that wait the kernel passed; with only that wait removed, it failed. The runs do not isolate the part0 release, the down_tile order or the other tile3 waits.

The trial argued from overlapping columns and forecast a RaceCondition. Worker 1 raised PsumBankConflict; the reported ACT read was the second copy, from BF16 column 512 on, while PE wrote F32 columns 0 to 167, so these bytes were disjoint.

In both passing versions PE waited on tile3 for ACT's copies of the last tile's turned rows before gate sums started in the bank that held them; without that wait, the changed kernel failed.

Read before the verdict: src/common/plan.py:20-99, src/jetmoe/plan.py:1-80, src/jetmoe/order.py:20-99, src/schedule.py:24-100, src/gemma/order_mlp.py:1-66, src/gemma/down.py:1-80, src/jetmoe/routed.py:1-80, src/common/exchange.py:50-128, src/jetmoe/overflow.py:30-108, src/common/ring.py:1-75.
